# Will this change to a Trainium2 kernel pass its check?

The kernel runs 3 model parts in a row (tinyllama, hgrn, minicpm2) on the 8 cores of one Trainium2 chip. It is written with Tile and Bass and kept as a source tree under src/, which a build step joins into one file. The check builds it, runs it in the instruction-level simulator with the race detector on, and compares the outputs with a reference. The source before the change passes.

## The change

~~~diff
--- a/src/common/consts.py
+++ b/src/common/consts.py
@@ -9,12 +9,13 @@
     ("warm", 1024, FIRST, LAST),
     ("turn", 256, FIRST, "attn"),
     ("mask", 256, FIRST, "attn"),
-    ("landing", 8192, "up2", LAST, 2),
+    ("landingy0A", 8192, "up2", "qkv3"), ("landingy0B", 8192, "up2", "qkv3"),
+    ("landingy1A", 8192, "tail", LAST), ("landingy1B", 8192, "tail", LAST), ("landingy2", 6144, "tail", LAST),
     ("vec_rows", 256, FIRST, "qkv"),
     ("vec", 34 * 4, FIRST, LAST),
     ("tiny", 64, FIRST, LAST, 48),
     ("sums", 768, "proj", "proj3", 3),
-    ("sums_all", 768, "proj", "tail", 4),
+    ("sums_all", 768, FIRST, "proj3", 4),
     ("pre", 1536, "upA", "proj3", 3),
     ("side", 384, "upA", "proj3", 3),
     ("lift", 384, "upA", "proj3", 2),
@@ -42,8 +43,4 @@
     t = cx.tile("mask", [128, 128], BF16)
     nc.gpsimd.memset(t[:], 0.0)
     nc.gpsimd.affine_select(out=t[:], in_=t[:], compare_op=ALU.is_ge, fill=MASKED, base=0, pattern=[[-1, 128]], channel_multiplier=1)
-def landings(cx):
-    cx.live["landings"] = [cx.tile("landing", [128, 4096], BF16) for _ in range(2)]
-    for t in cx["landings"]:
-        cx.nc.gpsimd.memset(t[:], 0.0)
 
--- a/src/common/exchange.py
+++ b/src/common/exchange.py
@@ -3,69 +3,67 @@
 from src.common.ctx import F32
 GROUPS = [list(range(8))]
 ARMS = 256
-RING = 48
-LOOSE = 2
+SLOTS = 64
 ROWS = "R p f -> S p R f"
-TO_RANK0 = "rank0"
 class Exchange:
-    def __init__(self, cx, order):
-        self.cx, self.order, self.at, self.unread = cx, order, -1, {}
+    def __init__(self, cx, groups):
+        self.cx, self.groups, self.at, self.todo, self.unread = cx, groups, -1, [], {}
         self._open_next()
     def _open_next(self):
         self.at += 1
-        if self.at == len(self.order):
+        if self.at == len(self.groups):
             return
-        cx, (name, stream, tiles) = self.cx, self.order[self.at]
-        self._settle(stream)
-        if stream == TO_RANK0:
-            cx["landings"].reverse()
-            landing = [cx["landings"][0][:]]
-        else:
-            landing = [cx.tile(buffer, shape, dtype, chunk)[:] for buffer, chunk, shape, dtype in tiles]
-        slots = RING if self.at == 0 else 4 if len(tiles) > 1 else 2
-        self.opening = cx.tc.collective(replica_groups=GROUPS, shared_outs=landing, sems=slots, stream=stream, alternate_barrier_sems=stream == TO_RANK0)
+        cx, group = self.cx, self.groups[self.at]
+        self.todo = [name for name, _ in group]
+        self._settle()
+        landing = [cx.tile(buffer, shape, dtype, chunk)[:] for _, tiles in group for buffer, chunk, shape, dtype in tiles]
+        slots = SLOTS if self.at == 0 else 2 * len(landing)
+        self.opening = cx.tc.collective(replica_groups=GROUPS, shared_outs=landing, sems=slots, stream=f"group{self.at % 2}")
         self.cc = self.opening.__enter__()
         self.free = list(self.cc.sems)
-    def _close(self):
-        self.opening.__exit__(None, None, None)
-        self._open_next()
-    def _settle(self, stream):
-        old = list(self.unread)[:-LOOSE] if len(self.unread) > LOOSE else []
-        for key in [*old, *(k for k in self.unread if k[0] == stream)]:
-            if key in self.unread:
-                cc, slot, count, sources = self.unread.pop(key)
-                cc.wait_inc(slot, count, acquire_for_writing=sources, block_collective=True)
+        for name in self.todo:
+            if "landing" + name in cx.live:
+                cx.nc.vector.memset(cx["landing" + name][:], 0.0)
+    def _sent(self, name):
+        assert self.todo.pop(0) == name, name
+        if not self.todo:
+            self.opening.__exit__(None, None, None)
+            self._open_next()
+    def _settle(self, loose=2):
+        for key in list(self.unread)[: max(len(self.unread) - loose, 0)]:
+            cc, slot, count, sources = self.unread.pop(key)
+            cc.wait_inc(slot, count, acquire_for_writing=sources, block_collective=True)
     def finish(self):
-        for key in list(self.unread):
-            self._settle(key[0])
+        self._settle(0)
     def send(self, name, parts, form="repeat", last=True):
-        assert self.order[self.at][0] == name, (self.order[self.at], name)
+        assert self.todo[0] == name, (self.todo, name)
+        self._settle(6)
         cc, arrived, read = self.cc, self.free.pop(), self.free.pop()
         total = 0
         for dst, src, pattern in parts:
             total += cc.remote_dma_broadcast_einops(dst, src, remote_sem=arrived, local_sem=read, **{form: pattern})
         cc.wait_inc(arrived, total, acquire=[dst for dst, _, _ in parts])
         count = len(parts) * self.cx.nc.gpsimd.remote_dma_broadcast_local_sem_inc
-        self.unread[self.order[self.at][1], name, last] = (cc, read, count, [src for _, src, _ in parts])
+        self.unread[name, last] = (cc, read, count, [src for _, src, _ in parts])
         if last:
-            self._close()
+            self._sent(name)
     def send_192(self, name, full, half, sent_full, sent_half):
         self.send(name, [(full, sent_full, ROWS), (half[0:64, 1:9], sent_half, ROWS), (half[64:128, 0:8], sent_half, ROWS)])
     def send_words(self, name, dst, src):
         self.send(name, [(dst[:].bitcast(F32), src[:].bitcast(F32), ROWS)])
     def send_to_rank0(self, name, shape, src):
-        assert self.order[self.at][0] == name, (self.order[self.at], name)
-        cx, cc = self.cx, self.cc
+        assert self.todo[0] == name, (self.todo, name)
+        cx, cc, arrived = self.cx, self.cc, self.free.pop()
         rows, width = shape
-        dst = cx["landings"][0][:rows, : 8 * width].rearrange("p (r f) -> p r f", r=8)
+        dst = cx["landing" + name][:rows, : 8 * width].rearrange("p (r f) -> p r f", r=8)
         for arm in cx.tc.SwitchCoreId([mybir.EngineType.Pool], n=ARMS):
             rank = arm.logical % 8
             peer = _route(arm, rank, 0)
-            cc.remote_dma(dst[:, rank], src, remote_sem=cc.sems[0], pid=peer.peer_pid, routing_id=peer.peer_routing_id, dma_engine_mask=peer.peer_dma_mask)
+            cc.remote_dma(dst[:, rank], src, remote_sem=arrived, pid=peer.peer_pid, routing_id=peer.peer_routing_id, dma_engine_mask=peer.peer_dma_mask)
             if rank == 0:
                 engines = sum(bin(_route(arm, r, 0).peer_dma_mask).count("1") for r in range(8))
-                cc.wait_inc(cc.sems[0], engines, acquire=[dst])
-        self._close()
+                cc.wait_inc(arrived, engines, acquire=[dst])
+        self._sent(name)
         return dst
 def _route(arm, sender, receiver):
     return get_cc_xor_peer_info(arm.logical - arm.logical % 8 + sender, sender ^ receiver, node_id_4=arm.node_id_4)
--- a/src/hgrn/plan.py
+++ b/src/hgrn/plan.py
@@ -8,9 +8,9 @@
     ("keep", 768, "gatesA", "gatesB", 4), ("leave", 768, "gatesA", "gatesB", 2), ("feed", 768, "gatesA", "gatesB", 4),
     ("lift2", 768, "gatesA", "gatesB", 2), ("side2", 384, "gatesA", "gatesB", 4), ("trail", 768, "gatesA", "gatesB", 4),
     ("z", 384, "gatesA", "tail", 4), ("z_full", 3072, "upB", "proj2B"), ("z_half", 3456, "upB", "proj2B"),
-    ("xn2", 1536, "downB", "proj3", 2), ("xg2", 768, "downB", "qkv3", 2), ("xg2_all", 6144, "gatesA", "proj3", 2),
+    ("xn2", 1536, "downB", "proj3", 2), ("xg2", 768, "downB", "qkv3", 2), ("xg2_allA", 6144, "gatesA", "proj3"), ("xg2_allB", 6144, "up2", "proj3"),
     ("row4", 768, "mid", "proj3", 2), ("hid2", 1536, "mid", "proj3", 3),
-    ("part2", 6144, "up2", "up3", 2), ("recv2", 6144, "gatesB", "proj3", 2),
+    ("part2", 6144, "up2", "up3", 2), ("recv2A", 6144, "up2", "proj3"), ("recv2T", 768, "tail", "proj3"), ("recv2D", 5376, "tail", "proj3"),
     ("y1", 1536, "up2", "fin3"), ("x3", 100, "tail", "mix"), ("x3_all", 832, "tail", "qkv3"),
 ]
 def rows_192(name):
@@ -32,13 +32,11 @@
 def _half(c):
     every = [128, 8, 2 * c.n]
     return {
-        "z": ("z" + c.name, c.name, [("z_full", c.name, [128, 8, c.n], BF16), ("z_half", c.name, [128, 9, c.n], BF16)]),
-        "xg2": ("xg2" + c.name, c.name, [("xg2_all", c.name, every, BF16), ("sums_all", "xg2" + c.name, [8, c.n], F32)]),
-        "y1": ("y1" + c.name, "rank0", []),
+        "z": [("z_full", c.name, [128, 8, c.n], BF16), ("z_half", c.name, [128, 9, c.n], BF16)],
+        "xg2": [("xg2_all", c.name, every, BF16), ("sums_all", "xg2" + c.name, [8, c.n], F32)],
+        "y1": [("landing", "y1" + c.name, [128, 4096], BF16)],
     }
-def _part(c, stream):
-    return ("part2" + c.name, stream, [("recv2", c.name, [128, 8, 2 * c.n], BF16)])
-EXCHANGES = {name + c.name: item for c in (A, B) for name, item in _half(c).items()}
-EXCHANGES |= {"part2A": _part(A, "A"), "part2T": _part(TAIL, "T"), "part2D": _part(BODY, "B")}
-EXCHANGES["x3"] = ("x3", "T", [("x3_all", "", [128, 8, 50], BF16)])
+EXCHANGES = {name + c.name: tiles for c in (A, B) for name, tiles in _half(c).items()}
+EXCHANGES |= {"part2" + c.name: [("recv2", c.name, [128, 8, 2 * c.n], BF16)] for c in (A, TAIL, BODY)}
+EXCHANGES["x3"] = [("x3_all", "", [128, 8, 50], BF16)]
 
--- a/src/minicpm2/plan.py
+++ b/src/minicpm2/plan.py
@@ -9,8 +9,8 @@
     ("qz", 1880, "up2", "scores"), ("own3", 48, "up2", "mix"), ("spread3", 48, "mix", "mix"),
     ("p3", 1284, "scores", "mix"), ("pT3", 720, "mix", "mix"), ("p_new", 144, "up2", "mix"),
     ("m4", 768, "mix", "mix"), ("mA", 48, "mix", "fin3"), ("mB", 48, "mix", "fin3"),
-    ("m_full", 384, "tail", "proj3"), ("m_half", 432, "tail", "proj3"),
-    ("xn3", 192, "proj3", "proj3"), ("sq3", 96, "proj3", "proj3"), ("x4", 100, "proj3", "fin3"), ("x4_all", 832, "qkv3", "fin3"),
+    ("m_full", 384, "tail", "proj3"), ("m_half", 448, "tail", "proj3"),
+    ("xn3", 192, "proj3", "proj3"), ("sq3", 96, "proj3", "proj3"), ("x4", 100, "proj3", "fin3"), ("x4_all", 832, "tail", "fin3"),
     ("h4", KT * 24 * 2, "up3", "up3"), ("side3", 960, "up3", "up3"), ("hid3", 960, "up3", "up3"), ("hidT3", 192, "up3", "up3"),
     ("part3", 768, "up3", "fin3"), ("y2", 768, "fin3", "fin3"),
 ]
@@ -30,12 +30,12 @@
     Load("wq3", "up2", "qkv3", by_ktiles(KT, 320, 12, lambda ins: [(at, ins["minicpm2_w_" + x]) for at, x in ((0, "q"), (192, "k"), (256, "v"))])),
     Load("v_past", "gatesB", "mix", _past("minicpm2_v_past")),
     Load("wp3", "upA", "proj3", rows_192("minicpm2_w_o_own")),
-    Load("wgu3", "qkv3", "up3", by_ktiles(KT, 960, 3, lambda ins: [(0, ins["minicpm2_w_gate"]), (480, ins["minicpm2_w_up"])])),
+    Load("wgu3", "scores", "up3", by_ktiles(KT, 960, 3, lambda ins: [(0, ins["minicpm2_w_gate"]), (480, ins["minicpm2_w_up"])])),
     Load("wd3", "mix", "up3", [([120, 4, 1536], _down)]),
 ]
 EXCHANGES = {
-    "m": ("m", "T", [("m_full", "", [128, 8, SEQS], BF16), ("m_half", "", [128, 9, SEQS], BF16)]),
-    "x4": ("x4", "T", [("x4_all", "", [128, 8, 50], BF16)]),
-    "y2": ("y2", "rank0", []),
+    "m": [("m_full", "", [128, 8, SEQS], BF16), ("m_half", "", [128, 9, SEQS], BF16)],
+    "x4": [("x4_all", "", [128, 8, 50], BF16)],
+    "y2": [("landing", "y2", [128, 8 * 384], BF16)],
 }
 
--- a/src/schedule.py
+++ b/src/schedule.py
@@ -11,9 +11,9 @@
 LOADS = p1.LOADS + p2.LOADS + p3.LOADS
 BUFFERS = consts.BUFFERS + p1.BUFFERS + p2.BUFFERS + p3.BUFFERS + [b for load in LOADS for b in load.buffers()]
 EXCHANGES = p1.EXCHANGES | p2.EXCHANGES | p3.EXCHANGES
-ORDER = (
-    "mixA", "mixB", "xg1A", "xg1B", "part1A", "y0gA", "zA", "xg2A", "part1B", "y0gB", "zB", "part2A", "xg2B",
-    "y0A", "part2T", "y0B", "x3", "m", "part2D", "y1A", "x4", "y1B", "y2",
+GROUPS = (
+    ("mixA", "mixB", "xg1A", "xg1B"), ("part1A",), ("y0gA",), ("zA",), ("xg2A", "part1B"), ("y0gB",), ("zB",),
+    ("part2A", "xg2B", "y0A", "y0B"), ("part2T", "x3", "m", "part2D", "y1A", "x4", "y1B", "y2"),
 )
 ORDERED = {getattr(mybir.EngineType, e) for e in ("PE", "Activation", "DVE", "Pool", "SP")}
 ANY = tuple(range(7))
@@ -37,18 +37,18 @@
     inputs.load(cx)
     inputs.load_small(cx)
     vectors.load(cx)
-    cx.stream.feed("wo1", "wgu1")
-    cx.exchange = Exchange(cx, [EXCHANGES[name] for name in ORDER])
+    cx.stream.feed("wo1", "wgu1", "wd1")
+    cx.exchange = Exchange(cx, [[(name, EXCHANGES[name]) for name in group] for group in GROUPS])
 def tinyllama(cx):
     qkv1.run(cx)
     consts.build(cx)
+    attention.run(cx, {1: lambda: attention.send(cx, A), 2: lambda: attention.send(cx, B)})
     vectors.turn(cx)
     gates.prepare(cx)
-    attention.run(cx, {1: lambda: attention.send(cx, A), 2: lambda: attention.send(cx, B)})
     go(project1.run(cx, A, 0), project1.run(cx, B, 1))
     up, scale = mlp1.up_by_rows(cx, A), mlp1.row(cx, A)
     cx.stream.hold(some(up, 1))
-    cx.stream.feed("wd1", "wg2", "wp2", "k_past", "wd2", "wp3")
+    cx.stream.feed("wg2", "wp2", "k_past", "wd2", "wp3")
     some(up, 6)
     some(scale, 1)
     some(up, 3)
@@ -92,7 +92,6 @@
     cx.stream.hold(some(gated, 1))
     cx.stream.feed("v_past")
     go(gated, scan.run(cx, B))
-    consts.landings(cx)
     qkv3.prepare(cx)
     go(up, mlp2.down(cx, A, ANY))
     projected = project2.run(cx, B, 6)
@@ -103,7 +102,7 @@
     go(projected, turning)
     tail, scale = mlp2.up(cx, TAIL, B, ANY, early=True), mlp2.row(cx, B)
     some(tail, 1)
-    go(scale, finish1.store(cx, A, 6), tail, mlp2.down(cx, TAIL, ANY), finish1.store(cx, B, 5))
+    go(scale, finish1.store(cx, A, 6), finish1.store(cx, B, 5), tail, mlp2.down(cx, TAIL, ANY))
 def minicpm2(cx):
     body = (unit for stage in (mlp2.up(cx, BODY, B, (0, 1, 2)), mlp2.down(cx, BODY, (0, 1, 2))) for unit in stage)
     go(finish2.reduce(cx, A, A, 6))
@@ -111,10 +110,10 @@
     go(finish2.reduce(cx, TAIL, B, 6))
     some(body, 1)
     asking = qkv3.run(cx)
-    cx.stream.hold(some(asking, 1))
-    cx.stream.feed("wgu3")
+    some(asking, 1)
     some(body, 1)
     go(asking)
+    cx.stream.feed("wgu3")
     scored = scores.run(cx)
     some(scored, 1)
     some(body, 1)
--- a/src/tinyllama/attention.py
+++ b/src/tinyllama/attention.py
@@ -1,55 +1,54 @@
-from src.common import matmul, softmax, transpose
+from src.common import softmax, transpose
 from src.common.ctx import BF16, F32
 from src.common.exchange import ROWS
 from src.tinyllama import qkv
 from src.tinyllama.config import HEADS, TT
-LAG_NORM, LAG_FLIP, LAG_MIX = 1, 2, 4
+LAG_FLIP, LAG_MIX = 1, 2
 def run(cx, after):
-    items = [(t, head) for t in range(TT) for head in range(HEADS)]
-    cx.live["mix_banks"] = [None] * (HEADS // 2)
+    items = [(t, pair) for t in range(TT) for pair in range(HEADS // 2)]
+    cx.live["mix_banks"] = [cx.bank([128, 384], F32, (4 + pair,)) for pair in range(HEADS // 2)]
     p, pT = {}, {}
+    qkv.tile(cx, 0)
     for n in range(len(items) + LAG_MIX):
         if n < len(items):
-            t, head = items[n]
-            if n == 0:
-                qkv.tile(cx, 0)
-            p[n] = _weights(cx, t, head)
-            matmul.keep_warm(cx, 512 if t < 2 else 256, 7)
-            if head == 1 and t + 1 < TT:
+            t, pair = items[n]
+            p[n] = _weights(cx, t, pair)
+            if pair == 0 and t + 1 < TT:
                 qkv.tile(cx, t + 1)
-        if 0 <= n - LAG_NORM < len(items):
-            weights, total = p[n - LAG_NORM]
-            softmax.normalise(cx, weights, total)
         if 0 <= n - LAG_FLIP < len(items):
-            pT[n - LAG_FLIP] = _flip(cx, p.pop(n - LAG_FLIP)[0], *items[n - LAG_FLIP])
+            pT[n - LAG_FLIP] = [_flip(cx, weights, total, items[n - LAG_FLIP][0]) for weights, total in p.pop(n - LAG_FLIP)]
         if 0 <= n - LAG_MIX:
-            t, head = items[n - LAG_MIX]
-            _mix(cx, pT.pop(n - LAG_MIX), t, head)
-            if head == HEADS - 1 and t in after:
+            t, pair = items[n - LAG_MIX]
+            _mix(cx, pT.pop(n - LAG_MIX), t, pair)
+            if pair == HEADS // 2 - 1 and t in after:
                 after[t]()
-def _weights(cx, t, head):
-    nc, at, keys = cx.nc, (head % 2) * 64, (t + 1) * 128
-    ps = cx.bank([128, keys], F32, (0, 1, 6))
-    q, k = cx["qT"][at : at + 64, head // 2, t * 128 : keys], cx["kT"][at : at + 64, :keys]
-    nc.tensor.matmul(ps[:], lhsT=q, rhs=k, start=True, stop=False)
-    nc.tensor.matmul(ps[:, t * 128 :], lhsT=cx["ident"][:], rhs=cx["mask"][:], start=False, stop=True)
-    p = cx.tile("p", [128, keys], BF16)
-    return p[:], softmax.exponents(cx, ps[:], p[:])
-def _flip(cx, p, t, head):
+def _weights(cx, t, pair):
+    nc, keys, out = cx.nc, (t + 1) * 128, []
+    banks = [cx.bank([128, keys], F32, (0, 1, 6)) for _ in range(2)]
+    for side, ps in enumerate(banks):
+        at = side * 64
+        q, k = cx["qT"][at : at + 64, pair, t * 128 : keys], cx["kT"][at : at + 64, :keys]
+        nc.tensor.matmul(ps[:], lhsT=q, rhs=k, start=True, stop=False)
+    for ps in banks:
+        nc.tensor.matmul(ps[:, t * 128 :], lhsT=cx["ident"][:], rhs=cx["mask"][:], start=False, stop=True)
+    for ps in banks:
+        p = cx.tile("p", [128, keys], BF16)
+        out.append((p[:], softmax.exponents(cx, ps[:], p[:])))
+    return out
+def _flip(cx, p, total, t):
     nc = cx.nc
+    softmax.normalise(cx, p, total)
     ps = cx.bank([128, t + 1, 128], BF16, (2, 3))
     for j in range(t + 1):
         transpose.to_bank(cx, ps[:, j, :], [(0, p[:, j * 128 : j * 128 + 128])])
     pT = cx.tile("pT", [128, t + 1, 128], BF16)
     nc.scalar.copy(pT[:], ps[:])
     return pT
-def _mix(cx, pT, t, head):
-    if t == 0 and head % 2 == 0:
-        cx["mix_banks"][head // 2] = cx.bank([128, 384], F32, (4 + head // 2,))
-    at = (head % 2) * 64
-    out = cx["mix_banks"][head // 2][at : at + 64, t * 128 : t * 128 + 128]
-    for j in range(t + 1):
-        cx.nc.tensor.matmul(out, lhsT=cx["v"][:, j, :], rhs=pT[:, j, :], start=j == 0, stop=j == t)
+def _mix(cx, both, t, pair):
+    for side, pT in enumerate(both):
+        out = cx["mix_banks"][pair][side * 64 : side * 64 + 64, t * 128 : t * 128 + 128]
+        for j in range(t + 1):
+            cx.nc.tensor.matmul(out, lhsT=cx["v"][:, j, :], rhs=pT[:, j, :], start=j == 0, stop=j == t)
 def send(cx, chunk):
     nc = cx.nc
     mixT = cx.tile("mixT", [128, 2, chunk.n], BF16)
--- a/src/tinyllama/plan.py
+++ b/src/tinyllama/plan.py
@@ -10,9 +10,9 @@
     ("qT", 1536, "qkv", "attn"), ("kT", 768, "qkv", "attn"), ("v", 384, "qkv", "attn"),
     ("p", 768, "attn", "attn", 5), ("pT", 768, "attn", "attn", 6),
     ("mixT", 768, "attn", "upA", 2), ("mix_all", 6144, "in", "proj", 2),
-    ("xn1", 1536, "proj", "mid", 2), ("xg1", 768, "proj", "upB", 2), ("xg1_allA", 6144, "attn", "upA"), ("xg1_allB", 6144, "attn", "upB"),
+    ("xn1", 1536, "proj", "mid", 2), ("xg1", 768, "proj", "upB", 2), ("xg1_allA", 6144, "in", "upA"), ("xg1_allB", 6144, "in", "upB"),
     ("row2", 768, "upA", "upB", 2), ("hid1A", 2304, "upA", "upB"), ("hid1B", 2304, "upA", "downB"),
-    ("part1", 6144, "upA", "gatesB"), ("recv1", 6144, "proj", "mid"),
+    ("part1", 6144, "upA", "gatesB"), ("recv1A", 6144, "proj", "upB"), ("recv1B", 6144, "gatesA", "mid"),
     ("y0", 768, "upB", "tail", 2), ("y0g", 768, "upB", "up2", 2), ("y0g_all", 6144, "upA", "gatesB"),
 ]
 def _p_major(name, chunk):
@@ -33,7 +33,7 @@
     Load("wq", "in", "qkv", [([128, 4, 256], _p_major("tinyllama_w_q", 4)(k)) for k in range(0, KT, 4)]),
     Load("wo1", "in", "proj", by_ktiles(KT, 256, 8, lambda ins: [(0, ins["tinyllama_w_o"])])),
     Load("wgu1", "in", "upB", by_ktiles(KT, 2 * HIDDEN + 64, 2, lambda ins: [(0, ins["tinyllama_w_gate"]), (HIDDEN + 64, ins["tinyllama_w_up"])])),
-    Load("wd1", "upA", "downB", _down + [([128, 1, 2048], _down_last, _pad)]),
+    Load("wd1", "in", "downB", _down + [([128, 1, 2048], _down_last, _pad)]),
 ]
 def join_ends(cx, piece):
     t = cx.stream.arrived["wgu1"][piece]
@@ -41,11 +41,11 @@
 def _half(c):
     every = [128, 8, 2 * c.n]
     return {
-        "mix": ("mix" + c.name, c.name, [("mix_all", c.name, every, BF16)]),
-        "xg1": ("xg1" + c.name, c.name, [("xg1_all", c.name, every, BF16), ("sums_all", "xg1" + c.name, [8, c.n], F32)]),
-        "part1": ("part1" + c.name, c.name, [("recv1", c.name, every, BF16)]),
-        "y0g": ("y0g" + c.name, c.name, [("y0g_all", c.name, every, BF16), ("sums_all", "y0g" + c.name, [8, c.n], F32)]),
-        "y0": ("y0" + c.name, "rank0", []),
+        "mix": [("mix_all", c.name, every, BF16)],
+        "xg1": [("xg1_all", c.name, every, BF16), ("sums_all", "xg1" + c.name, [8, c.n], F32)],
+        "part1": [("recv1", c.name, every, BF16)],
+        "y0g": [("y0g_all", c.name, every, BF16), ("sums_all", "y0g" + c.name, [8, c.n], F32)],
+        "y0": [("landing", "y0" + c.name, [128, 4096], BF16)],
     }
-EXCHANGES = {name + c.name: item for c in (A, B) for name, item in _half(c).items()}
+EXCHANGES = {name + c.name: tiles for c in (A, B) for name, tiles in _half(c).items()}
 
--- a/src/tinyllama/qkv.py
+++ b/src/tinyllama/qkv.py
@@ -1,4 +1,4 @@
-from src.common import matmul, norm, transpose
+from src.common import norm, transpose
 from src.common.ctx import ALU, BF16, F32
 from src.tinyllama import inputs
 from src.tinyllama.config import D, KT, TT
@@ -13,12 +13,12 @@
     for k in range(KT):
         if k == 4:
             inputs.spread(cx)
+        if k == 11:
+            _tables(cx)
         for ps, w in zip(banks, weights):
             nc.tensor.matmul(ps[:], lhsT=w(k), rhs=cx["h1"][:, k, :], start=k == 0, stop=k == KT - 1)
-    matmul.keep_warm(cx, 4096, 0)
     kv, q0, q1 = banks
     raw_kv, raw_q = cx.tile("raw_kv", [128, 384], BF16), cx.tile("raw_q", [128, 2, 384], BF16)
-    _tables(cx)
     nc.scalar.mul(raw_kv[0:64], kv[0:64], 0.125)
     nc.vector.tensor_copy(raw_q[:, 0, :], q0[:])
     nc.scalar.copy(raw_q[:, 1, :], q1[:])
~~~

## Review

The diff regroups the exchanges into nine collectives, adds dedicated landing tiles and reorders attention. In what order do the stages run in src/schedule.py?

~~~text
$ cat -n src/schedule.py | sed -n '1,80p'
1	from concourse import bass, mybir
2	from src.common import arena, consts, matmul, vectors
3	from src.common.chunks import A, B, BODY, TAIL
4	from src.common.ctx import BF16, F32, Ctx
5	from src.common.exchange import Exchange
6	from src.common.stream import Stream
7	from src.common.weave import run as go, some
8	from src.tinyllama import plan as p1, inputs, qkv as qkv1, attention, project as project1, mlp as mlp1, finish as finish1
9	from src.hgrn import plan as p2, gates, scan, project as project2, mlp as mlp2, finish as finish2
10	from src.minicpm2 import plan as p3, cache, qkv as qkv3, scores, mix, project as project3, mlp as mlp3, finish as finish3
11	LOADS = p1.LOADS + p2.LOADS + p3.LOADS
12	BUFFERS = consts.BUFFERS + p1.BUFFERS + p2.BUFFERS + p3.BUFFERS + [b for load in LOADS for b in load.buffers()]
13	EXCHANGES = p1.EXCHANGES | p2.EXCHANGES | p3.EXCHANGES
14	ORDER = (
15	    "mixA", "mixB", "xg1A", "xg1B", "part1A", "y0gA", "zA", "xg2A", "part1B", "y0gB", "zB", "part2A", "xg2B",
16	    "y0A", "part2T", "y0B", "x3", "m", "part2D", "y1A", "x4", "y1B", "y2",
17	)
18	ORDERED = {getattr(mybir.EngineType, e) for e in ("PE", "Activation", "DVE", "Pool", "SP")}
19	ANY = tuple(range(7))
20	def run(tc, ins, outs):
21	    places = arena.solve(BUFFERS)
22	    with tc.tile_pool(name="arena", bufs=1) as sbuf, tc.psum_pool(name="banks", bufs=1) as psum:
23	        cx = Ctx(tc, dict(ins), outs, sbuf, psum, places)
24	        owned = bass.ds((cx.pid % 6) * 256, 256)
25	        for name in ("hgrn_w_o", "minicpm2_w_o"):
26	            cx.ins[name + "_own"] = cx.ins[name][:, owned]
27	        cx.stream = Stream(cx, LOADS)
28	        with tc.manual_schedule(engines=ORDERED):
29	            start(cx)
30	            hgrn(cx, tinyllama(cx))
31	            minicpm2(cx)
32	            cx.exchange.finish()
33	def start(cx):
34	    consts.warm(cx)
35	    consts.identity(cx, "ident", BF16)
36	    consts.identity(cx, "ident32", F32)
37	    inputs.load(cx)
38	    inputs.load_small(cx)
39	    vectors.load(cx)
40	    cx.stream.feed("wo1", "wgu1")
41	    cx.exchange = Exchange(cx, [EXCHANGES[name] for name in ORDER])
42	def tinyllama(cx):
43	    qkv1.run(cx)
44	    consts.build(cx)
45	    vectors.turn(cx)
46	    gates.prepare(cx)
47	    attention.run(cx, {1: lambda: attention.send(cx, A), 2: lambda: attention.send(cx, B)})
48	    go(project1.run(cx, A, 0), project1.run(cx, B, 1))
49	    up, scale = mlp1.up_by_rows(cx, A), mlp1.row(cx, A)
50	    cx.stream.hold(some(up, 1))
51	    cx.stream.feed("wd1", "wg2", "wp2", "k_past", "wd2", "wp3")
52	    some(up, 6)
53	    some(scale, 1)
54	    some(up, 3)
55	    go(scale)
56	    some(up, 4)
57	    scale, down = mlp1.row(cx, B), mlp1.down(cx, A, ANY)
58	    some(scale, 1)
59	    go(up)
60	    up = mlp1.up(cx, B, early=True)
61	    some(up, 1)
62	    go(scale)
63	    some(up, 1)
64	    go(down)
65	    return up
66	def hgrn(cx, up):
67	    summed = finish1.reduce(cx, A, 6)
68	    some(up, 2)
69	    some(summed, 1)
70	    some(up, 1)
71	    go(summed)
72	    go(up)
73	    cx.stream.feed("wgu2", count=3)
74	    p2.join_ends(cx)
75	    go(gates.run(cx, A, (0, 1, 2, 3, 4)), scan.run(cx, A))
76	    down, projected = mlp1.down(cx, B, ANY), project2.run(cx, A, 6)
77	    some(down, 6)
78	    cx.stream.hold(some(projected, 1))
79	    cx.stream.feed("wgu2")
80	    some(down, 1)
~~~

How does src/common/arena.py turn the phase names of the BUFFERS tables into byte offsets?

~~~text
$ cat -n src/common/arena.py | sed -n '1,33p'
1	import random
2	from src.common.timeline import STAGE
3	LIMIT = 207 * 1024
4	ALIGN = 32
5	TRIES = 2000
6	def solve(buffers):
7	    rows = []
8	    for name, size, first, last, *slots in buffers:
9	        step, slots = -(-size // ALIGN) * ALIGN, slots[0] if slots else 1
10	        rows.append((step * slots, name, STAGE[first], STAGE[last], step, slots))
11	    assert len({r[1] for r in rows}) == len(rows), "two buffers share a name"
12	    tops = []
13	    for seed in range(TRIES):
14	        shuffle = random.Random(seed)
15	        weight = {r[1]: r[0] * (r[3] - r[2] + 2) * shuffle.uniform(0.4, 1.0) for r in rows}
16	        places, top = _place(sorted(rows, key=lambda r: (-weight[r[1]], r[1])))
17	        if top <= LIMIT:
18	            return places
19	        tops.append(top)
20	    raise AssertionError(f"no room: {min(tops)}; needed by stage {_needed(rows)}")
21	def _place(rows):
22	    placed, places = [], {}
23	    for total, name, first, last, step, slots in rows:
24	        at = 0
25	        for low, high in sorted((o, o + t) for o, t, f, l in placed if f <= last and first <= l):
26	            if at + total <= low:
27	                break
28	            at = max(at, high)
29	        placed.append((at, total, first, last))
30	        places[name] = (at, step, slots)
31	    return places, max(o + t for o, t, _, _ in placed)
32	def _needed(rows):
33	    return {stage: sum(r[0] for r in rows if r[2] <= n <= r[3]) for stage, n in STAGE.items()}
~~~

src/common/arena.py places each buffer by its first and last stage, lets disjoint stage ranges share bytes, and raises an error above 207 * 1024 bytes. How does src/common/ctx.py make a tile from such a place?

~~~text
$ cat -n src/common/ctx.py | sed -n '1,28p'
1	from concourse import mybir
2	BF16, F32, I32 = mybir.dt.bfloat16, mybir.dt.float32, mybir.dt.int32
3	ALU, ACT = mybir.AluOpType, mybir.ActivationFunctionType
4	BANK = 2048
5	class Ctx:
6	    def __init__(self, tc, ins, outs, sbuf, psum, places):
7	        self.tc, self.nc, self.ins, self.outs = tc, tc.nc, ins, outs
8	        self.sbuf, self.psum, self.places = sbuf, psum, places
9	        self.live, self.turns = {}, {}
10	        self.pid = self.nc.sync.partition_id()
11	    def tile(self, name, shape, dtype, chunk=""):
12	        place = name + chunk if name + chunk in self.places else name
13	        offset, step, slots = self.places[place]
14	        turn = self.turns.get(place, 0)
15	        self.turns[place] = turn + 1
16	        size = 2 if dtype == BF16 else 4
17	        for n in shape[1:]:
18	            size *= n
19	        assert size <= step, f"{name}: {size} bytes in a buffer of {step}"
20	        t = self.sbuf.tile(list(shape), dtype, offset=offset + (turn % slots) * step, name=f"{name}{turn}")
21	        self.live[name + chunk] = t
22	        return t
23	    def __getitem__(self, name):
24	        return self.live[name]
25	    def bank(self, shape, dtype, ring):
26	        turn = self.turns.get(ring, 0)
27	        self.turns[ring] = turn + 1
28	        return self.psum.tile(list(shape), dtype, offset=ring[turn % len(ring)] * BANK, name=f"bank{ring[turn % len(ring)]}")
~~~

src/common/arena.py imports STAGE from src/common/timeline.py, which decides which lifetimes overlap. What is the order of the stages in that file?

~~~text
$ grep -rnE . src/common/timeline.py
1:NAMES = (
2:    "in", "qkv", "attn", "proj",
3:    "upA",
4:    "upB",
5:    "gatesA",
6:    "downB",
7:    "mid",
8:    "gatesB",
9:    "up2",
10:    "proj2B",
11:    "tail",
12:    "qkv3", "scores", "mix", "proj3",
13:    "up3", "fin3",
14:)
15:STAGE = {name: n for n, name in enumerate(NAMES)}
16:FIRST, LAST = NAMES[0], NAMES[-1]
~~~

The old exchange.py opens a collective per exchange, while the change opens nine with up to eight exchanges each and issues vector memsets on shared landing tiles after entry. Where does lib/concourse name the collective, block_collective, acquire_for_writing, shared_outs and alternate_barrier_sems?

~~~text
$ grep -rnE 'def collective|class .*Collective|block_collective|acquire_for_writing|shared_outs|alternate_barrier_sems' lib/concourse
(library or docs, not printed)
~~~

consts.py keeps vec_rows only to stage qkv, while the change runs vectors.turn after attention. Does vectors.turn read vec_rows, and which banks does it take?

~~~text
$ cat -n src/common/vectors.py | sed -n '1,31p'
1	from concourse import bass
2	from src.common.ctx import BF16, F32
3	ROWS = {
4	    "tinyllama_g_m": 0, "hgrn_g_a": 2, "hgrn_g_m": 4, "hgrn_b_u": 6, "hgrn_b_f": 8, "minicpm2_g_a": 10, "minicpm2_g_m": 22,
5	}
6	COUNT = 34
7	OWNED = ("hgrn_g_a", "hgrn_g_m")
8	def load(cx):
9	    nc = cx.nc
10	    t = cx.tile("vec_rows", [COUNT, 128], BF16)
11	    nc.vector.memset(t[:], 0.0)
12	    for name, row in ROWS.items():
13	        v = cx.ins[name]
14	        v = v[bass.ds((cx.pid % 6) * 256, 256)] if name in OWNED else v[:]
15	        queue = nc.sync if name in OWNED else nc.scalar
16	        full = v.shape[0] // 128
17	        queue.dma_start(out=t[row : row + full, :], in_=v[: full * 128].rearrange("(r c) -> r c", c=128))
18	        if v.shape[0] % 128:
19	            queue.dma_start(out=t[row + full : row + full + 1, : v.shape[0] % 128], in_=v[full * 128 :].rearrange("(r c) -> r c", r=1))
20	    b = cx.tile("bias_o", [1, 256], BF16)
21	    nc.sync.dma_start(out=b[:], in_=cx.ins["hgrn_b_o"][bass.ds((cx.pid % 6) * 256, 256)].unsqueeze(0))
22	def turn(cx):
23	    nc, t = cx.nc, cx["vec_rows"]
24	    ps = cx.bank([128, COUNT], BF16, (7,))
25	    nc.tensor.transpose(ps[:], t[:], cx["ident"][:COUNT, :COUNT])
26	    nc.vector.tensor_copy(cx.tile("vec", [128, COUNT], F32)[:], ps[:])
27	def columns(cx, name, count):
28	    return cx["vec"][:, ROWS[name] : ROWS[name] + count]
29	def column(cx, name, n=0):
30	    at = ROWS[name] + n
31	    return cx["vec"][:, at : at + 1]
~~~

vectors.py line 25 reads vec_rows on the tensor engine into bank 7, so vec_rows is now read after attn-stage tiles exist. The settle counts in the change depend on how many sends each exchange makes. Which lines in src/ send, and which of them pass last=False?

~~~text
$ grep -rnE '\.send\(|send_192|send_words|send_to_rank0|last=|exchange\.' src
src/minicpm2/mix.py:39:    cx.exchange.send_192("m", cx["m_full"], cx["m_half"], mA[:], mB[:])
src/minicpm2/project.py:21:    cx.exchange.send_words("x4", cx["x4_all"], x4)
src/minicpm2/finish.py:5:    recv = cx.exchange.send_to_rank0("y2", (128, 384), cx["part3"][:])
src/schedule.py:32:            cx.exchange.finish()
src/schedule.py:47:    attention.run(cx, {1: lambda: attention.send(cx, A), 2: lambda: attention.send(cx, B)})
src/common/matmul.py:2:def accumulate(cx, targets, ktiles, first=True, last=True):
src/common/exchange.py:41:    def send(self, name, parts, form="repeat", last=True):
src/common/exchange.py:52:    def send_192(self, name, full, half, sent_full, sent_half):
src/common/exchange.py:53:        self.send(name, [(full, sent_full, ROWS), (half[0:64, 1:9], sent_half, ROWS), (half[64:128, 0:8], sent_half, ROWS)])
src/common/exchange.py:54:    def send_words(self, name, dst, src):
src/common/exchange.py:55:        self.send(name, [(dst[:].bitcast(F32), src[:].bitcast(F32), ROWS)])
src/common/exchange.py:56:    def send_to_rank0(self, name, shape, src):
src/common/residual.py:16:    cx.exchange.send(name + chunk.name, [(every[:], sent[:].rearrange("p m t -> p (m t)"), ROWS)], last=False)
src/common/residual.py:24:    cx.exchange.send(name + chunk.name, [(cx["sums_all" + name + chunk.name][:], sums[:], "R p f -> S (R p) f")])
src/common/residual.py:34:    every = cx.exchange.send_to_rank0(name + chunk.name, (rows, groups * 256), own[:].rearrange("p g c -> p (g c)"))
src/tinyllama/mlp.py:59:    cx.exchange.send("part1" + chunk.name, [(recv[:], part[:].rearrange("p s m t -> p s (m t)"), "R p S f -> S p R f")], form="rearrange")
src/tinyllama/attention.py:58:    cx.exchange.send("mix" + chunk.name, [(cx["mix_all" + chunk.name][:], mixT[:].rearrange("p m t -> p (m t)"), ROWS)])
src/hgrn/mlp.py:32:    cx.exchange.send("part2" + part.name, [(recv[:], out[:].rearrange("p s m t -> p s (m t)"), "R p S f -> S p R f")], form="rearrange")
src/hgrn/finish.py:19:    cx.exchange.send_words("x3", cx["x3_all"], x3)
src/hgrn/scan.py:15:    cx.exchange.send_192("z" + chunk.name, cx["z_full" + chunk.name], cx["z_half" + chunk.name], sent[0][:], sent[1][:])
~~~

The lib search showed TileCollectiveContext at tile.py line 603. Where does tile.py enter the collective and emit the ready signal?

~~~text
$ grep -rnE 'def (collective|wait_inc|__enter__|__exit__|_enter|_ready|remote_dma|_announce|settled)|ready signal|shared_outs|RING_SIZE|ring of collective|local write' lib/concourse/tile.py
(library or docs, not printed)
~~~

The search in tile.py pointed to lines 2266 to 2271 for the collective itself. Is the ready signal emitted at entry, before a local write such as the vector memset?

~~~text
$ cat -n lib/concourse/tile.py | sed -n '2266,2345p'
(library or docs, not printed)
~~~

Line 2311 of tile.py yields after allocation, so memsets come after the barrier starts. The vec_rows overlap depends on which buffers fill stages in to attn. What sizes and stages do the rows and loads of src/tinyllama/plan.py have?

~~~text
$ cat -n src/tinyllama/plan.py | sed -n '1,50p'
1	from src.common.chunks import A, B
2	from src.common.ctx import BF16, F32
3	from src.common.stream import Load, by_ktiles
4	from src.tinyllama.config import HIDDEN, KT
5	BUFFERS = [
6	    ("x", 4096, "in", "qkv", 3), ("x_own", 1536, "in", "proj"), ("junk", 4096, "in", "qkv"), ("h1", 12288, "in", "qkv"),
7	    ("sums1", 12, "in", "qkv"), ("gain1", 32, "in", "qkv"), ("wkv", 4096, "in", "qkv"),
8	    ("angles", 768, "in", "qkv", 2), ("turned", 1536, "qkv", "attn", 2), ("row1", 1536, "qkv", "qkv"),
9	    ("raw_kv", 768, "qkv", "attn"), ("raw_q", 1536, "qkv", "attn"), ("rot", 1024, "attn", "attn", 6),
10	    ("qT", 1536, "qkv", "attn"), ("kT", 768, "qkv", "attn"), ("v", 384, "qkv", "attn"),
11	    ("p", 768, "attn", "attn", 5), ("pT", 768, "attn", "attn", 6),
12	    ("mixT", 768, "attn", "upA", 2), ("mix_all", 6144, "in", "proj", 2),
13	    ("xn1", 1536, "proj", "mid", 2), ("xg1", 768, "proj", "upB", 2), ("xg1_allA", 6144, "attn", "upA"), ("xg1_allB", 6144, "attn", "upB"),
14	    ("row2", 768, "upA", "upB", 2), ("hid1A", 2304, "upA", "upB"), ("hid1B", 2304, "upA", "downB"),
15	    ("part1", 6144, "upA", "gatesB"), ("recv1", 6144, "proj", "mid"),
16	    ("y0", 768, "upB", "tail", 2), ("y0g", 768, "upB", "up2", 2), ("y0g_all", 6144, "upA", "gatesB"),
17	]
18	def _p_major(name, chunk):
19	    def piece(k):
20	        def fill(ins, t):
21	            return [(t[:], ins[name].rearrange("(p kt) n -> p kt n", kt=KT)[:, k : k + chunk])]
22	        return fill
23	    return piece
24	def _kv_piece(ins, t):
25	    return [(t[:, i], ins["tinyllama_w_" + x].rearrange("(p kt) n -> p kt n", kt=KT)) for i, x in enumerate("kv")]
26	def _down_last(ins, t):
27	    return [(t[0:64, 0], ins["tinyllama_w_down"][640:704])]
28	def _pad(nc, t):
29	    nc.vector.memset(t[64:128, 0], 0.0)
30	_down = by_ktiles(5, 2048, 2, lambda ins: [(0, ins["tinyllama_w_down"][0:640])])
31	LOADS = [
32	    Load("wkv_raw", "in", "qkv", [([128, 2, KT, 64], _kv_piece)]),
33	    Load("wq", "in", "qkv", [([128, 4, 256], _p_major("tinyllama_w_q", 4)(k)) for k in range(0, KT, 4)]),
34	    Load("wo1", "in", "proj", by_ktiles(KT, 256, 8, lambda ins: [(0, ins["tinyllama_w_o"])])),
35	    Load("wgu1", "in", "upB", by_ktiles(KT, 2 * HIDDEN + 64, 2, lambda ins: [(0, ins["tinyllama_w_gate"]), (HIDDEN + 64, ins["tinyllama_w_up"])])),
36	    Load("wd1", "upA", "downB", _down + [([128, 1, 2048], _down_last, _pad)]),
37	]
38	def join_ends(cx, piece):
39	    t = cx.stream.arrived["wgu1"][piece]
40	    cx.nc.scalar.copy(t[:, :, HIDDEN : HIDDEN + 64], t[:, :, 2 * HIDDEN :])
41	def _half(c):
42	    every = [128, 8, 2 * c.n]
43	    return {
44	        "mix": ("mix" + c.name, c.name, [("mix_all", c.name, every, BF16)]),
45	        "xg1": ("xg1" + c.name, c.name, [("xg1_all", c.name, every, BF16), ("sums_all", "xg1" + c.name, [8, c.n], F32)]),
46	        "part1": ("part1" + c.name, c.name, [("recv1", c.name, every, BF16)]),
47	        "y0g": ("y0g" + c.name, c.name, [("y0g_all", c.name, every, BF16), ("sums_all", "y0g" + c.name, [8, c.n], F32)]),
48	        "y0": ("y0" + c.name, "rank0", []),
49	    }
50	EXCHANGES = {name + c.name: item for c in (A, B) for name, item in _half(c).items()}
~~~

src/tinyllama/plan.py gives p, pT and rot attn-only stages, with h1 and x freed after qkv. The vector memset of the y0 landings comes after entry. What do the functions of src/common/residual.py run before they send?

~~~text
$ cat -n src/common/residual.py | sed -n '1,37p'
1	from src.common import vectors
2	from src.common.ctx import ACT, ALU, BF16, F32
3	from src.common.exchange import ROWS
4	def reduce_received(cx, received, residual, out, ring):
5	    nc, n = cx.nc, received.shape[2]
6	    ps = cx.bank([128, n], F32, ring)
7	    for r in range(8):
8	        nc.tensor.matmul(ps[:], lhsT=cx["ident"][:], rhs=received[:, r, :], start=r == 0, stop=r == 7)
9	    nc.vector.tensor_tensor(out=out, in0=ps[:].rearrange("p (m t) -> p m t", m=2), in1=residual, op=ALU.add)
10	def gather_with_gain(cx, chunk, x, gain, name):
11	    n = chunk.n
12	    sent = cx.tile(name, [128, 2, n], BF16)
13	    g = vectors.columns(cx, gain, 2).unsqueeze(2).to_broadcast([128, 2, n])
14	    cx.nc.vector.tensor_tensor(out=sent[:], in0=x, in1=g, op=ALU.mult)
15	    every = cx[name + "_all" + chunk.name]
16	    cx.exchange.send(name + chunk.name, [(every[:], sent[:].rearrange("p m t -> p (m t)"), ROWS)], last=False)
17	def send_sums(cx, chunk, name):
18	    nc, n, sq = cx.nc, chunk.n, cx["sq" + name + chunk.name]
19	    ps = cx.bank([1, n], F32, (7,))
20	    for m in range(2):
21	        nc.tensor.matmul(ps[:], lhsT=cx["ones"][:], rhs=sq[:, m, :], start=m == 0, stop=m == 1)
22	    sums = cx.tile("sums", [1, n], F32)
23	    nc.vector.tensor_copy(sums[:], ps[:])
24	    cx.exchange.send(name + chunk.name, [(cx["sums_all" + name + chunk.name][:], sums[:], "R p f -> S (R p) f")])
25	def store(cx, name, cols, chunk, out, owners, ring):
26	    nc, groups = cx.nc, chunk.groups
27	    rows = chunk.n // groups
28	    own = cx.tile("y_own", [rows, groups, 256], BF16)
29	    for g in range(groups):
30	        ps = cx.bank([rows, 256], BF16, ring)
31	        for m in range(2):
32	            nc.tensor.transpose(ps[:, m * 128 : (m + 1) * 128], cols[:, m, g * rows : (g + 1) * rows], cx["ident"][:])
33	        nc.scalar.copy(own[:, g, :], ps[:])
34	    every = cx.exchange.send_to_rank0(name + chunk.name, (rows, groups * 256), own[:].rearrange("p g c -> p (g c)"))
35	    out = out[chunk.lo : chunk.lo + chunk.n].rearrange("(g p) (r c) -> p g r c", p=rows, r=owners)
36	    for g in range(groups):
37	        nc.sync.dma_start(out=out[:, g], in_=every[:, :owners, g * 256 : g * 256 + 256])
~~~

Residual.py shows that sums and gather run on vector before the xg2B sends, and store copies on scalar before y0A. The last open rule is what reading vec_rows does if p or rot has taken its bytes. What do the docs say of pool.tile with offset?

~~~text
$ grep -rnE 'offset=N|tile\([^)]*offset=|placed by .?offset|manual(ly)? placed' docs
(library or docs, not printed)
~~~

Line 48 of 02-tile.md, cut off in the print, says that tiles with offsets may overlap and that a tile's first write waits for tiles written earlier; that this covers their later uses is likely, not read. The solved offsets were not printed: does vec_rows share bytes with an attn tile?

## Verdict

1. The change runs vectors.turn after attention.run. vectors.py line 25 reads vec_rows on the tensor engine, but consts.py still ends vec_rows at qkv. arena.py line 25 may therefore place p, pT or rot (attn to attn) or mixT (attn to upA) on its bytes. Before, the read preceded attention.
2. If they share bytes, the first write of p, pT, rot or mixT likely waits for that transpose, which stands behind attention's matmuls in the manual order of PE; the _mix matmuls need pT, which is made from p. For p and pT this is a cycle. The offsets come from a random search and were not worked out, so the overlap is likely, not shown.
3. Landing memsets on vector follow the barrier's start (tile.py line 2311). residual.py lines 14 and 23 place vector work before the xg2B sends; that peers' y0A waits for it through mlp2.row is likely, not read.
4. Before x4 six sends are unread (two of xg2B, part2T, x3, m, part2D), so _settle(6) waits for none of them. xg2 ends at qkv3 and wgu3 starts at scores: whether they share bytes stays open.
5. The first hazard weighs most: deadlock.

Forecast: deadlock.

## The check

~~~text
tile_stack_tinyllama_hgrn_minicpm2.py: 41 modules, 1369 lines
E   concourse.bass_interp.DeadlockException: Deadlock detected!
E   Tile wg2.00_887 (needed by I-5043, InstRemoteWaitInc from src/common/stream.py:35) is waiting for a slot of tag 'offset=22528 bytes=5120 bufs=1 align_bytes=32' of pool 'arena' (bufs=1); live tiles on the bytes of that tag's free slots: mix_all1_249.
E   Tile pT5_631 (needed by I-632, InstTensorCopy from src/tinyllama/attention.py:45) is waiting for a slot of tag 'offset=55872 bytes=512 bufs=1 align_bytes=32' of pool 'arena' (bufs=1); live tiles on the bytes of that tag's free slots: vec_rows0_156.
E   Tile bank3_662 (needed by I-663, InstMatmult from src/common/transpose.py:6) is waiting for a slot of tag 'offset=6144 bytes=2048 bufs=1 align_bytes=32' of pool 'banks' (bufs=1); all of that tag's slots are held by bank3_628.
E   If the tiles on a line above must be live at the same time, raise bufs= for their tag or give some of them another tag.
E   If tiles on the same bytes must be live at the same time, give one of them other bytes, for example with offset= or a larger ring window.
Core 0 deadlocked waiting for tile slot wg2.00_887 (space=SB, bytes=655360, tag=Some("offset=22528 bytes=5120 bufs=1 align_bytes=32_arena_95")) in I-5043
Core 0 deadlocked waiting for tile slot pT5_631 (space=SB, bytes=65536, tag=Some("offset=55872 bytes=512 bufs=1 align_bytes=32_arena_95")) in I-632
Core 0 deadlocked waiting for tile slot bank3_662 (space=PSUM, bytes=262144, tag=Some("offset=6144 bytes=2048 bufs=1 align_bytes=32_banks_98")) in I-663
(cores stuck: [0]; every core's waits and its program are in check.log)
1 failed
~~~

## Finding the cause

The run answered that pT5_631 waits for bytes held by vec_rows0_156 at offset 55872, so the overlap is real. The change also moved gates.prepare behind attention. Which tiles does gates.prepare read and make?

~~~text
$ grep -rnE . src/hgrn/gates.py
1:from src.common import glu, matmul, norm, vectors
2:from src.common.ctx import ACT, ALU, BF16, F32
3:from src.hgrn.config import D, KT, OWNERS
4:COLUMNS = {"f0": 0, "u0": 256, "f1u1": 128, "y0": 448, "y1": 512}
5:def prepare(cx):
6:    half = cx.tile("half_bias", [128, 2], F32)
7:    cx.nc.vector.tensor_scalar(out=half[:], in0=vectors.columns(cx, "hgrn_b_f", 2), scalar1=1.5, scalar2=0.5, op0=ALU.add, op1=ALU.mult)
8:def run(cx, chunk, banks):
9:    x, n = cx["y0g_all" + chunk.name], chunk.n
10:    ktiles = [(k, x[:, k // 2, (k % 2) * n : (k % 2) * n + n]) for k in range(KT)]
11:    ps, keeps = {}, []
12:    scale = norm.gathered_row(cx, cx["sums_ally0g" + chunk.name][:OWNERS], chunk.groups, D, "row3", (7,), chunk.name)
13:    for (name, at), bank in zip(COLUMNS.items(), banks):
14:        ps[name] = cx.bank([128, n], F32, (bank,))
15:        last = matmul.accumulate(cx, [(ps[name][:], lambda k: cx.stream.ktile("wg2", k)[:, at : at + 128])], ktiles)
16:        if name == "f0":
17:            next(scale)
18:        if name == "f1u1":
19:            next(scale)
20:            row = cx["row3" + chunk.name]
21:            keeps.append(_keep_and_feed(cx, 0, ps["f0"][:], ps["u0"][:], row))
22:            keeps.append(_keep_and_feed(cx, 1, ps[name][0:64], ps[name][64:128], row))
23:        yield last
24:    sides = [cx.tile("side2", [rows, n], BF16) for rows in (128, 64)]
25:    glu.silu_scaled(cx, ps["y0"][:], row[:], sides[0][:])
26:    glu.silu_scaled(cx, ps["y1"][64:128], row[64:128], sides[1][:])
27:    cx.live["channels" + chunk.name] = [(*keep, side) for keep, side in zip(keeps, sides)]
28:def _keep_and_feed(cx, n, f, u, row):
29:    nc, (rows, tokens) = cx.nc, f.shape
30:    shape = [rows, tokens]
31:    pre, tanh = cx.tile("gate_pre", shape, F32), cx.tile("gate_tanh", shape, F32)
32:    nc.vector.tensor_tensor(out=pre[:], in0=f, in1=row[:rows], op=ALU.mult)
33:    nc.scalar.activation(out=tanh[:], in_=pre[:], func=ACT.Tanh, scale=0.5, bias=cx["half_bias"][:rows, n : n + 1])
34:    lift, feed = cx.tile("lift2", shape, F32), cx.tile("feed", shape, F32)
35:    at = u.start_partition()
36:    nc.vector.tensor_tensor(out=lift[:], in0=u, in1=row[at : at + rows], op=ALU.mult)
37:    keep, leave = cx.tile("keep", shape, F32), cx.tile("leave", shape, F32)
38:    nc.vector.tensor_scalar(out=leave[:], in0=tanh[:], scalar1=-0.5, scalar2=0.5, op0=ALU.mult, op1=ALU.add)
39:    nc.vector.tensor_scalar(out=keep[:], in0=tanh[:], scalar1=0.5, scalar2=0.5, op0=ALU.mult, op1=ALU.add)
40:    nc.vector.scalar_tensor_tensor(out=feed[:], in0=lift[:], scalar=vectors.column(cx, "hgrn_b_u", n)[:rows], in1=leave[:], op0=ALU.add, op1=ALU.mult)
(41 lines in all)
~~~

A second buffer with an end too early could give a build deadlock again. What stages do the remaining buffer rows of src/hgrn/plan.py have, with the bias rows that vectors.load and gates use?

~~~text
$ grep -rnE '\("|Load\(' src/hgrn/plan.py
6:    ("half_bias", 8, "in", "gatesB"), ("bias_o", 512, "in", "proj2B"), ("ones_row", 384, "in", "proj2B"),
7:    ("row3", 768, "gatesA", "gatesB", 2), ("gate_pre", 768, "gatesA", "gatesB", 2), ("gate_tanh", 768, "gatesA", "gatesB", 2),
8:    ("keep", 768, "gatesA", "gatesB", 4), ("leave", 768, "gatesA", "gatesB", 2), ("feed", 768, "gatesA", "gatesB", 4),
9:    ("lift2", 768, "gatesA", "gatesB", 2), ("side2", 384, "gatesA", "gatesB", 4), ("trail", 768, "gatesA", "gatesB", 4),
10:    ("z", 384, "gatesA", "tail", 4), ("z_full", 3072, "upB", "proj2B"), ("z_half", 3456, "upB", "proj2B"),
11:    ("xn2", 1536, "downB", "proj3", 2), ("xg2", 768, "downB", "qkv3", 2), ("xg2_allA", 6144, "gatesA", "proj3"), ("xg2_allB", 6144, "up2", "proj3"),
12:    ("row4", 768, "mid", "proj3", 2), ("hid2", 1536, "mid", "proj3", 3),
13:    ("part2", 6144, "up2", "up3", 2), ("recv2A", 6144, "up2", "proj3"), ("recv2T", 768, "tail", "proj3"), ("recv2D", 5376, "tail", "proj3"),
14:    ("y1", 1536, "up2", "fin3"), ("x3", 100, "tail", "mix"), ("x3_all", 832, "tail", "qkv3"),
19:        whole = src.rearrange("(c r) n -> r c n", r=192)
20:        pairs = src.rearrange("(j h r) n -> h r j n", h=2, r=192)
24:    Load("wg2", "upA", "gatesB", by_ktiles(KT, 640, 4, lambda ins: [(0, ins["hgrn_w_f"]), (256, ins["hgrn_w_u"]), (448, ins["hgrn_w_y"])])),
25:    Load("wp2", "upA", "proj2B", rows_192("hgrn_w_o_own")),
26:    Load("wgu2", "gatesA", "proj3", by_ktiles(KT, 1024, 3, lambda ins: [(0, ins["hgrn_w_mgate"]), (512, ins["hgrn_w_mup"])])),
27:    Load("wd2", "upA", "proj3", by_ktiles(4, 1536, 2, lambda ins: [(0, ins["hgrn_w_mdown"])])),
35:        "z": [("z_full", c.name, [128, 8, c.n], BF16), ("z_half", c.name, [128, 9, c.n], BF16)],
36:        "xg2": [("xg2_all", c.name, every, BF16), ("sums_all", "xg2" + c.name, [8, c.n], F32)],
37:        "y1": [("landing", "y1" + c.name, [128, 4096], BF16)],
40:EXCHANGES |= {"part2" + c.name: [("recv2", c.name, [128, 8, 2 * c.n], BF16)] for c in (A, TAIL, BODY)}
41:EXCHANGES["x3"] = [("x3_all", "", [128, 8, 50], BF16)]
~~~

gates.py line 7 reads vec, which consts.py keeps to LAST, and line 6 makes half_bias, whose row starts at in and ends at gatesB, so gates.prepare opens no second early end. Does the kernel pass when the lifetime of vec_rows reaches stage attn?

The scheduler names pT5_631, made for attention.py line 45, waiting for offset 55872, where vec_rows0_156 is live. consts.py ends vec_rows at stage qkv, and pT belongs to stage attn, so arena.py line 25 lets both share these bytes. The change moved vectors.turn in src/schedule.py behind attention.run, and vectors.py line 25 is there the transpose that reads vec_rows. That transpose follows attention's matmuls in the manual order of PE, and the _mix matmuls need pT. pT waits for vec_rows to be released, its release waits for the transpose, and the transpose waits behind _mix: a cycle. The waits of bank3_662 and of wg2.00_887 on mix_all1_249 likely follow from it, as attention and project1 cannot finish.

~~~diff
--- a/src/common/consts.py
+++ b/src/common/consts.py
@@ -11,7 +11,7 @@
     ("mask", 256, FIRST, "attn"),
     ("landingy0A", 8192, "up2", "qkv3"), ("landingy0B", 8192, "up2", "qkv3"),
     ("landingy1A", 8192, "tail", LAST), ("landingy1B", 8192, "tail", LAST), ("landingy2", 6144, "tail", LAST),
-    ("vec_rows", 256, FIRST, "qkv"),
+    ("vec_rows", 256, FIRST, "attn"),
     ("vec", 34 * 4, FIRST, LAST),
     ("tiny", 64, FIRST, LAST, 48),
     ("sums", 768, "proj", "proj3", 3),
~~~

The arena keeps vec_rows apart from p, pT, rot and mixT, so the build likely orders attention and the transpose behind it, and the kernel likely passes. Open risks are the late waits for xg2B's sources and the landing memsets behind the barrier's start.

~~~text
tile_stack_tinyllama_hgrn_minicpm2.py: 41 modules, 1369 lines
Relative error of output 0 in the simulator: 4.647e-03
Relative error of output 1 in the simulator: 6.338e-03
Relative error of output 2 in the simulator: 6.594e-03
1 passed
~~~

## Why

The change moves vectors.turn in src/schedule.py behind attention.run, while src/common/consts.py still ends vec_rows at stage qkv. The arena may then give its bytes to an attn tile: the build stopped with pT5_631 waiting at offset 55872 for vec_rows0_156. The transpose in vectors.py line 25, the late reader of vec_rows, stands in PE's manual order behind the _mix matmuls that need pT, which closes a cycle. Ending vec_rows at attn, the one edit, let the kernel pass. The arena was solved anew with that edit, so the runs do not isolate why the waits of wg2.00_887 and bank3_662 vanished too. In these runs the build deadlocked with vec_rows read after attention but ended at qkv; the kernel passed with the lifetime carried to attn.

Read before the verdict: src/schedule.py:1-80, src/common/arena.py:1-33, src/common/ctx.py:1-28, src/common/vectors.py:1-31, lib/concourse/tile.py:2266-2345, src/tinyllama/plan.py:1-50, src/common/residual.py:1-37.
